# Will this change to a Trainium2 kernel pass its check?

The kernel runs 3 model parts in a row (switch, bloom560, glmedge) on the 8 cores of one Trainium2 chip. It is written with Tile and Bass and kept as a source tree under src/, which a build step joins into one file. The check builds it, runs it in the instruction-level simulator with the race detector on, and compares the outputs with a reference. The source before the change passes.

## The change

~~~diff
--- a/src/bloom560/load.py
+++ b/src/bloom560/load.py
@@ -28,7 +28,7 @@
         tile = getattr(k.a, f"wu2_{c}")
         k.stream.load(tile, tile[:], w[:, c, :])
 def load_down(k, chunks):
-    w = k.ins["bloom560_w_down"][:, :].rearrange("(c k p) f -> c p k f", p=128, k=4)
+    w = k.ins["bloom560_w_down"][:, :].rearrange("(c p k) f -> c p k f", p=128, k=4)
     tiles = {c: getattr(k.a, f"wd2_{c}") for c in chunks}
     return {c: k.stream.load(tile, tile[:], w[c, :, :, :]) for c, tile in tiles.items()}
 def load_row_biases(k):
--- a/src/bloom560/mlp.py
+++ b/src/bloom560/mlp.py
@@ -14,10 +14,10 @@
                 if g == 0:
                     ready[t][0].wait(nc.tensor, ready[t][1])
                 w = getattr(a, f"wu2_{t}")
-                last = nc.tensor.matmul(bank[:, 128 * (m % 4) : 128 * (m % 4) + 128], w[:, 128 * m : 128 * m + 128], a.h3t[:, t, :], start=t == 0, stop=t == KT - 1)
+                last = nc.tensor.matmul(bank[:, 128 * (m % 4) : 128 * (m % 4) + 128], w[:, 512 * g + m % 4 : 512 * g + 512 : 4], a.h3t[:, t, :], start=t == 0, stop=t == KT - 1)
         pe.wait(s, pe(last))
         for m in range(4 * g, 4 * g + 4):
-            last = s.activation(a.hid2[:, m, :], bank[:, 128 * (m % 4) : 128 * (m % 4) + 128], ACTF.Gelu_apprx_tanh, bias=turned(a, "bloom560_b_up", m))
+            last = s.activation(a.hid2[:, m, :], bank[:, 128 * (m % 4) : 128 * (m % 4) + 128], ACTF.Gelu_apprx_tanh, bias=turned(a, "bloom560_b_up", 8 * (m % 4) + g))
         ticks.append(act(last))
     return ticks
 def down(k, ticks, late):
--- a/src/bloom560/sections.py
+++ b/src/bloom560/sections.py
@@ -22,7 +22,7 @@
 def attend(k):
     with section(
         k, "bloom_attention",
-        pe="ps ident vrows wraw2 ba2 wext2 bx2 wqkv2 zall2_0 zall2_1 vt2 qa2 qb2 k2 p2 pt2 v2 nat2 zeros",
+        pe="ps ident vrows vquads wraw2 ba2 wext2 bx2 wqkv2 zall2_0 zall2_1 vt2 qa2 qb2 k2 p2 pt2 v2 nat2 zeros",
         act="ps zeros bias2 qa2 vt2 v2 s2 negm2 p2 pt2 mix2",
         dve="ps cols bias2 qa2 qb2 k2 v2 alibi2 negm2 s2 pt2 rec2 nat2 mix2",
         pool="strip3",
--- a/src/common/columns.py
+++ b/src/common/columns.py
@@ -1,17 +1,20 @@
 from src.common.arena import BF
-TURNED = (("bloom560_b_up", 32), ("bloom560_b_q", 1), ("bloom560_b_k", 1), ("bloom560_b_v", 1))
-AT, NT = {}, 0
-for _name, _n in TURNED:
-    AT[_name] = NT
-    NT += _n
+QUADS, ROWS = "bloom560_b_up", ("bloom560_b_q", "bloom560_b_k", "bloom560_b_v")
+AT = {QUADS: 0} | {name: 32 + i for i, name in enumerate(ROWS)}
+NT = 32 + len(ROWS)
 def direct(k, tile, name, n, first=0, rows=128):
     vec = k.ins[name][:]
     return k.stream.load(tile, tile[0:rows, 0:n], vec[first : first + rows * n].rearrange("(p c) -> p c", c=n))
 def load_turned(k):
-    rows = k.a.vrows
-    return [k.stream.load(rows, rows[AT[name] : AT[name] + n, :], k.ins[name][:].rearrange("(c p) -> c p", p=128)) for name, n in TURNED]
+    a, st, ins = k.a, k.stream, k.ins
+    for i, name in enumerate(ROWS):
+        st.load(a.vrows, a.vrows[i : i + 1, :], ins[name][:].unsqueeze(0))
+    st.load(a.vquads, a.vquads[0:8, :], ins[QUADS][:].rearrange("(c f) -> c f", c=8))
 def turn(k, out):
-    return k.nc.tensor.transpose(out.bitcast(BF)[:, 0:NT], k.a.vrows[0:NT, :], k.a.ident[0:NT, 0:NT])
+    a, t, n, out = k.a, k.nc.tensor, len(ROWS), out.bitcast(BF)
+    for i in range(4):
+        t.transpose(out[:, 8 * i : 8 * i + 8], a.vquads[0:8, i::4], a.ident[0:8, 0:8])
+    return t.transpose(out[:, 32:NT], a.vrows[0:n, :], a.ident[0:n, 0:n])
 def turned(a, name, i=0):
     return a.cols[:, AT[name] + i : AT[name] + i + 1]
 
--- a/src/common/constants.py
+++ b/src/common/constants.py
@@ -4,7 +4,7 @@
 from src.common.kernel import ALU
 PLAN = stack(
     C0,
-    ("vrows", [128], BF),
+    ("vrows", [128], BF), ("vquads", [512], BF),
     ("cols", [NT], F32),
     ("ga1", [6], BF), ("gm1", [6], BF), ("ga1f", [6], F32), ("gm1f", [6], F32),
     ("ident", [128], BF),
--- a/src/glmedge/load.py
+++ b/src/glmedge/load.py
@@ -8,7 +8,7 @@
         got[name] = [st.load(tile, tile[:, h, :, :], w[h, :, :, :]) for h in range(2)]
     return got
 def load_down(k):
-    w = k.ins["glmedge_w_down"][:, :].rearrange("(k p) f -> p k f", p=128)
+    w = k.ins["glmedge_w_down"][:, :].rearrange("(p k) f -> p k f", p=128)
     for i in range(0, 6, 2):
         k.stream.load(k.a.wd3, k.a.wd3[:, i : i + 2, :], w[:, i : i + 2, :])
 
--- a/src/glmedge/mlp.py
+++ b/src/glmedge/mlp.py
@@ -46,7 +46,7 @@
                 out = a.bank(3 + 2 * i + first // 4)[:, 128 * (m % 4) : 128 * (m % 4) + 128]
                 for t in range(KT):
                     act.wait(nc.tensor, turned[i or t // 4])
-                    last = nc.tensor.matmul(out, w[:, 0, t, 128 * m : 128 * m + 128], a.x4[:, t, :], start=t == 0, stop=t == KT - 1)
+                    last = nc.tensor.matmul(out, w[:, 0, t, m::FT], a.x4[:, t, :], start=t == 0, stop=t == KT - 1)
             tick = pe(last)
             pe.wait(v if i else s, tick)
             lo, hi = 128 * first, 128 * (first + n)
--- a/src/switch/experts.py
+++ b/src/switch/experts.py
@@ -22,9 +22,9 @@
     def arriving():
         for t, (c, tick) in enumerate(ready):
             c.wait(nc.tensor, tick)
-            yield a.w_e_gate[:, t, 0:128], a.hc[:, t, :]
+            yield a.w_e_gate[:, t, 0::FT], a.hc[:, t, :]
     for m in range(FT):
-        out, cols = a.bank((5, 6, 4, 7)[m % 4]), slice(128 * m, 128 * m + 128)
+        out, cols = a.bank((5, 6, 4, 7)[m % 4]), slice(m, None, FT)
         if m >= 4:
             dve.wait(nc.tensor, ticks[m - 4])
         if m:
--- a/src/switch/load.py
+++ b/src/switch/load.py
@@ -16,8 +16,7 @@
     k.stream.load(k.a.xo, k.a.xo[:], src(k.ins["switch_x"], k.pid_sp * (32 * D), (256 * D, 4), (D, 32), (1, D)))
 def load_expert(k, name):
     tile = getattr(k.a, f"w_e_{name}")
-    order = "e (k p) f -> p (e k) f" if name == "down" else "e (p k) f -> p (e k) f"
-    w = k.ins[f"switch_w_{name}"][bass.ds(k.pid_sp, 1), :, :].rearrange(order, p=128)
+    w = k.ins[f"switch_w_{name}"][bass.ds(k.pid_sp, 1), :, :].rearrange("e (p k) f -> p (e k) f", p=128)
     n = tile.shape[1] // 3
     return [k.stream.load(tile, tile[:, n * i : n * i + n, :], w[:, n * i : n * i + n, :]) for i in range(3)]
 
~~~

## Review

The diff adds the tile vquads to PLAN in src/common/constants.py and rewrites load_turned and turn in src/common/columns.py. Who names vrows, load_turned, turn, turned and direct in src/, and where are the loads and transposes called?

~~~text
$ grep -rnE 'vrows|vquads|load_turned|[^a-z_]turn\(|turned\(|TURNED|[^A-Z]NT[^A-Z]|direct\(|PLAN|C0' src
src/main.py:27:    arena = Arena(tc, constants.PLAN, switch_plan.PLAN, switch_plan.ROUTE, switch_plan.FALLBACK, bloom_plan.PLAN, glm_plan.PLAN)
src/bloom560/sections.py:25:        pe="ps ident vrows wraw2 ba2 wext2 bx2 wqkv2 zall2_0 zall2_1 vt2 qa2 qb2 k2 p2 pt2 v2 nat2 zeros",
src/bloom560/mlp.py:20:            last = s.activation(a.hid2[:, m, :], bank[:, 128 * (m % 4) : 128 * (m % 4) + 128], ACTF.Gelu_apprx_tanh, bias=turned(a, "bloom560_b_up", m))
src/bloom560/plan.py:2:PLAN = {
src/bloom560/attention.py:1:from src.bloom560.qkv import K, Q, TURNED, V, Projection
src/bloom560/attention.py:20:            self.wait_for(1, TURNED)
src/bloom560/attention.py:22:    def turn(self, u, *only):
src/bloom560/attention.py:25:        super().turn(u, *only)
src/bloom560/attention.py:28:            self.wait_for(u // 8, TURNED)
src/bloom560/prepare.py:45:    pe.wait(v, pe(columns.turn(k, a.bank(7))))
src/bloom560/prepare.py:46:    cols = dve(v.tensor_copy(a.cols[:], a.bank(7).bitcast(BF)[:, 0 : columns.NT]))
src/bloom560/load.py:12:        columns.direct(k, ext, name, 6, first=768, rows=42)
src/bloom560/load.py:17:        columns.direct(k, tile, name, 6)
src/bloom560/load.py:19:        columns.direct(k, tile, name, 8)
src/bloom560/qkv.py:4:Q, K, V, TURNED = range(4)
src/bloom560/qkv.py:33:    def turn(self):
src/bloom560/qkv.py:37:        vt = a.bank(self.banks[TURNED], dtype=BF)[:, 0:512]
src/bloom560/qkv.py:42:        self.ticks[TURNED] = [(k.act, k.act(nc.scalar.copy(out, vt.rearrange("p (i h e) -> p i h e", i=4, h=2))))]
src/switch/sections.py:24:        got_c = columns.direct(k, a.ga1, "switch_g_a", 6)
src/switch/sections.py:41:                x.turn(i // 2)
src/switch/sections.py:47:        columns.direct(k, a.gm1, "switch_g_m", 6)
src/switch/sections.py:67:                x.turn(i // 2)
src/switch/sections.py:74:        columns.load_turned(k)
src/switch/sections.py:116:        route.turn(k, route.receiver(k))
src/switch/route.py:60:def turn(k, ready):
src/switch/front.py:5:TURNED = (0, 4, 5)
src/switch/front.py:35:    def turn(self, j):
src/switch/front.py:44:                last = nc.tensor.transpose(a.bank(TURNED[c // 2], dtype=BF)[:, at : at + 128], a.x1all[:, i, c::KT], a.ident[:])
src/switch/front.py:52:            out, in_, g = a.h1t[:, c, 512 * n : 512 * n + 512], a.bank(TURNED[b], dtype=BF)[:, 512 * (c % 2) :][:, 0:512], a.ga1f[:, c : c + 1]
src/switch/plan.py:5:PLAN = {
src/switch/attention.py:27:    def turn(self, u, *only):
src/switch/attention.py:30:        super().turn(u, *only)
src/common/arena.py:8:C0 = 206_848
src/common/constants.py:2:from src.common.arena import BF, C0, F32, stack
src/common/constants.py:5:PLAN = stack(
src/common/constants.py:6:    C0,
src/common/constants.py:7:    ("vrows", [128], BF),
src/common/constants.py:8:    ("cols", [NT], F32),
src/common/columns.py:2:TURNED = (("bloom560_b_up", 32), ("bloom560_b_q", 1), ("bloom560_b_k", 1), ("bloom560_b_v", 1))
src/common/columns.py:3:AT, NT = {}, 0
(57 lines in all)
~~~

The grep showed the turned bank filled at src/bloom560/prepare.py:45, load_turned called at src/switch/sections.py:74, and PLAN stacked from C0 = 206_848 in src/common/arena.py:8; hazards are a constants area that outgrows SBUF, and a load wait that now misses. How does arena.py place tiles, and what limit does it check?

~~~text
$ cat -n src/common/arena.py | sed -n '1,70p'
1	from concourse import mybir
2	BF, F32, I32 = mybir.dt.bfloat16, mybir.dt.float32, mybir.dt.int32
3	SIZE = {BF: 2, F32: 4, I32: 4}
4	BYTES = 210_944
5	W0 = 0
6	WD2, WU2, WO2, WQ2 = 0, 65_536, 131_072, 147_456
7	A0 = 158_208
8	C0 = 206_848
9	def nbytes(free, dtype):
10	    n = SIZE[dtype]
11	    for x in free:
12	        n *= x
13	    return n
14	class Arena:
15	    def __init__(self, tc, *plans):
16	        nc = tc.nc
17	        nc.alloc_sbuf_tensor("arena", [128, BYTES], mybir.dt.uint8)
18	        base = nc.sbuf_base - BYTES
19	        self.plan = {}
20	        for plan in plans:
21	            for name, (offset, free, dtype) in plan.items():
22	                assert name not in self.plan and offset % 32 == 0 and offset + nbytes(free, dtype) <= BYTES, name
23	                self.plan[name] = (offset, free, dtype)
24	                setattr(self, name, nc.alloc_sbuf_tensor_at(name, [128, *free], dtype, offset=base + offset))
25	        self.ps = nc.alloc_psum_tensor("ps", [128, 4096], F32)
26	    def first_column(self, name):
27	        column = getattr(self, name)[:]
28	        while len(column.shape) > 2:
29	            column = column[:, 0]
30	        return column[:, 0:1]
31	    def bank(self, b, n=1, dtype=F32):
32	        view = self.ps[:, 512 * b : 512 * (b + n)]
33	        return view if dtype == F32 else view.bitcast(dtype)
34	def stack(base, *items, end=BYTES):
35	    plan, at = {}, base
36	    for name, free, dtype in items:
37	        plan[name] = (at, free, dtype)
38	        at += -(-nbytes(free, dtype) // 32) * 32
39	    assert at <= end, (items[-1][0], at, end)
40	    return plan
~~~

arena.py:4, 8, 38 and 39 showed the limit: the stack from C0 = 206_848 must end at or below BYTES = 210_944, each item rounded up to 32 bytes. From the constants.py hunk, what are the sizes of PLAN's items, and so does another [512] BF fit?

~~~text
$ cat -n src/common/constants.py | sed -n '1,60p'
1	import concourse.bass as bass
2	from src.common.arena import BF, C0, F32, stack
3	from src.common.columns import NT
4	from src.common.kernel import ALU
5	PLAN = stack(
6	    C0,
7	    ("vrows", [128], BF),
8	    ("cols", [NT], F32),
9	    ("ga1", [6], BF), ("gm1", [6], BF), ("ga1f", [6], F32), ("gm1f", [6], F32),
10	    ("ident", [128], BF),
11	    ("flip", [128], BF),
12	    ("below", [128], BF),
13	    ("blocks", [128], BF),
14	    ("ones", [128], BF),
15	    ("zeros", [512], BF),
16	    ("same16", [16], BF),
17	    ("side", [4], F32),
18	    ("sides", [2], F32),
19	)
20	ALL = "side ident flip below blocks ones zeros count pos16 counti"
21	def ramp(k, tile, fill, compare, pattern, base=0, step=1):
22	    return k.nc.gpsimd.affine_select(out=tile, in_=tile, pattern=pattern, compare_op=compare, fill=fill, base=base, channel_multiplier=step)
23	def begin(k):
24	    a, g, pool = k.a, k.nc.gpsimd, k.pool
25	    g.memset(a.zeros[:], 0.0)
26	    g.memset(a.side[:], 1.0)
27	    pool.wait(g, pool(g.memset(a.ident[:], 0.0)))
28	    ramp(k, a.ident[:], 1.0, ALU.not_equal, [[-1, 128]])
29	    for i in range(3):
30	        base, step = (-64, 1) if i == 1 else (63, -1)
31	        last = ramp(k, a.side[:, i : i + 1], 0.0, ALU.is_ge, [[0, 1]], base=base, step=step)
32	    return pool(last)
33	def build(k):
34	    a, g, pool = k.a, k.nc.gpsimd, k.pool
35	    for tile in (a.flip, a.below, a.blocks):
36	        g.memset(tile[:], 0.0)
37	    early = pool(g.memset(a.ones[:], 1.0))
38	    pool.wait(g, early)
39	    ramp(k, a.flip[:], 1.0, ALU.not_equal, [[1, 128]], base=-127)
40	    ramp(k, a.below[:], 1.0, ALU.is_ge, [[-1, 128]])
41	    ramp(k, a.blocks[:], 0.0625, ALU.is_ge, [[-16, 8], [0, 16]])
42	    g.iota(a.counti[:, 0:192], pattern=[[1, 192]], base=0, channel_multiplier=0)
43	    pool.wait(g, pool(g.iota(a.counti[:, 192:256], pattern=[[1, 64]], base=128, channel_multiplier=0)))
44	    pool.wait(g, pool(g.tensor_copy(a.count[:], a.counti[:])))
45	    pool.wait(g, pool(g.iota(a.counti[:, 0:32], pattern=[[16, 2], [1, 16]], base=0, channel_multiplier=0)))
46	    pool.wait(g, pool(g.tensor_copy(a.pos16[:].rearrange("p a j -> p (a j)"), a.counti[:, 0:32])))
47	    return pool(g.iota(a.counti[:, 0:1], pattern=[[0, 1]], base=0, channel_multiplier=1))
48	def sides(k, early):
49	    k.pool.wait(k.nc.vector, early)
50	    return k.dve(k.nc.vector.tensor_copy(k.a.sides[:], k.a.side[:, bass.ds(k.half, 2)]))
51	def build_rows(k):
52	    a, v, dve = k.a, k.nc.vector, k.dve
53	    dve.wait(v, dve(v.tensor_scalar(a.counti[:, 0:1], a.counti[:, 0:1], 15, None, op0=ALU.bitwise_and)))
54	    dve.wait(v, dve(v.tensor_copy(a.row16[:, 0:1], a.counti[:, 0:1])))
55	    v.tensor_scalar(a.same16[:], a.count[:, 0:16], a.row16[:, 0:1], None, op0=ALU.is_equal)
56	    return dve(v.tensor_scalar(a.row16[:, 1:2], a.row16[:, 0:1], 16.0, None, op0=ALU.add))
~~~

constants.py:5-19 with vquads added and NT = 35 totals 256+1024+160+32+32+32+32+5*256+1024+32+32+32 = 3968 bytes, so the stack ends at 210_816, within BYTES = 210_944; whether another plan places tiles above the old end 209_792 is open. From the earlier hit at prepare.py:45, what wait precedes the transposes?

~~~text
$ cat -n src/bloom560/prepare.py | sed -n '1,60p'
1	from src.bloom560.config import BIG, KIN
2	from src.common import columns
3	from src.common.arena import BF
4	from src.common.kernel import ACTF, ALU
5	def zero(k):
6	    a, g = k.a, k.nc.gpsimd
7	    for tile in (a.gx2, a.bx2):
8	        g.memset(tile[:], 0.0)
9	    return k.pool(g.memset(a.wext2[:, :, 4:6, :], 0.0))
10	def pad(k):
11	    a, v = k.a, k.nc.vector
12	    k.act.wait(v, k.act.n)
13	    v.memset(a.qa2[64:128, :], 0.0)
14	    v.memset(a.qb2[0:64, :], 0.0)
15	    k.dve(v.memset(a.v2[:, :, :, 64:65], 1.0))
16	def alongside(k):
17	    a, g, v, s, pool, dve, act = k.a, k.nc.gpsimd, k.nc.vector, k.nc.scalar, k.pool, k.dve, k.act
18	    ints = a.alibi2[:, 1, :].bitcast(a.counti.dtype)
19	    pool.wait(v, pool(g.iota(ints, pattern=[[1, 1024]], base=-896, channel_multiplier=-1)))
20	    dve.wait(v, dve(v.tensor_scalar_mul(a.alibi2[:, 0, :], ints, a.slope2[:, 0:1])))
21	    yield
22	    scaled = dve(v.tensor_scalar_mul(a.alibi2[:, 1, :], ints, a.slope2[:, 1:2]))
23	    yield
24	    dve.wait(g, scaled)
25	    for h in range(2):
26	        out = a.alibi2[:, h, :]
27	        last = g.affine_select(out=out, in_=out, pattern=[[-1, 1024]], compare_op=ALU.is_ge, fill=-BIG, base=896, channel_multiplier=1)
28	    pool(last)
29	    for f, b in ((a.ga2f, a.ga2), (a.gx2f, a.gx2), (a.gm2f, a.gm2)):
30	        v.tensor_copy(f[:], b[:])
31	    cast = dve(v.tensor_copy(a.bm2f[:], a.bm2[:]))
32	    dve.wait(s, cast)
33	    dve.wait(v, cast)
34	    scaled = None
35	    for t in range(KIN + 1):
36	        if scaled is not None:
37	            act.wait(v, scaled)
38	            out = a.wqkv2[0:43, t - 1, :, :]
39	            dve(v.scalar_tensor_tensor(out, a.wext2[0:43, :, t - 1, :], a.gx2f[0:43, t - 1 : t], out, op0=ALU.mult, op1=ALU.add))
40	        if t < KIN:
41	            scaled = act(s.activation(a.wqkv2[:, t, :, :], a.wraw2[:, :, t, :], ACTF.Copy, scale=a.ga2f[:, t : t + 1]))
42	        yield
43	def biases(k):
44	    nc, a, v, pe, dve = k.nc, k.a, k.nc.vector, k.pe, k.dve
45	    pe.wait(v, pe(columns.turn(k, a.bank(7))))
46	    cols = dve(v.tensor_copy(a.cols[:], a.bank(7).bitcast(BF)[:, 0 : columns.NT]))
47	    dve.wait(nc.tensor, cols)
48	    pad(k)
49	    for m in range(3):
50	        out = a.bank(7)[:, m : m + 1]
51	        for t in range(KIN):
52	            nc.tensor.matmul(out, a.wraw2[:, m, t, :], a.ba2[:, t : t + 1], start=t == 0, stop=False)
53	        for t in range(KIN):
54	            last = nc.tensor.matmul(out, a.wext2[0:43, m, t, :], a.bx2[0:43, t : t + 1], start=False, stop=t == KIN - 1)
55	    pe.wait(v, pe(last))
56	    dve.wait(v, cols)
57	    at = columns.AT["bloom560_b_q"]
58	    dve.wait(v, dve(v.tensor_tensor(a.bias2[:, 0:3], a.bank(7)[:, 0:3], a.cols[:, at : at + 3], op=ALU.add)))
59	    return dve(v.tensor_scalar(a.bias2[:, 3:4], a.bias2[:, 0:1], 0.125, None, op0=ALU.mult))
~~~

The first grep gave src/switch/sections.py:74 as the caller of load_turned. Is the list it returns used by any wait in the lines around that load?

~~~text
$ cat -n src/switch/sections.py | sed -n '50,120p'
50	        x.square(4)
51	        k.dve.wait(nc.vector, gain)
52	        x.out(0, 1)
53	        x.square(5)
54	        x.rstd(2)
55	        x.out(0, 0)
56	        x.out(0, 2)
57	        landed(nc.tensor, got_w[qkv.K])
58	        first_k = qkv.project(k, qkv.K, 0, x)
59	        landed(nc.tensor, got_w[qkv.Q])
60	        first_q = qkv.project(k, qkv.Q, 0, x)
61	        x.square(6)
62	        x.square(7)
63	        x.rstd(3)
64	        for i in range(4, 8):
65	            x.scale(i)
66	            if i % 2:
67	                x.turn(i // 2)
68	        k.dve.wait(nc.gpsimd, k.dve.n)
69	        ones = k.pool(nc.gpsimd.memset(a.v1[:, :, :, 64:65], 1.0))
70	        late = constants.build(k)
71	        zeros = k.pool(nc.gpsimd.memset(a.mix1[:], 0.0))
72	        bloom_load.load_qkv(k, prepare.zero(k))
73	        bloom_load.load_vectors(k)
74	        columns.load_turned(k)
75	        keys = [qkv.keys(k, 0, first_k, on_act=True)]
76	        for b in range(3):
77	            x.out(1, b)
78	        landed(nc.tensor, got_w[qkv.V])
79	        keys[0][0].wait(nc.tensor, keys[0][1])
80	        qkv.project_v(k, 0, x, range(2))
81	        second_k = qkv.project(k, qkv.K, 1, x)
82	        queries = qkv.queries(k, 0, first_q, on_act=True)
83	        k.dve.wait(nc.vector, sides)
84	        own = qkv.own(k, 0, queries)
85	        first_v = qkv.project_v(k, 0, x, range(2, 4))
86	        keys.append(qkv.keys(k, 1, second_k, on_act=True))
87	        first_v = qkv.values(k, 0, first_v, ones)
88	        for ticket in got_b:
89	            nc.vector.wait_ge(*ticket)
90	        k.pool.wait(nc.vector, zeros)
91	        k.pool.wait(nc.scalar, zeros)
92	        k.pool.wait(nc.tensor, late)
93	        attention.Attention(k, x, ones, {0: [*keys, (k.dve, own)], 1: [(k.act, first_v)]}).run()
94	def dispatch(k):
95	    a = k.a
96	    with section(
97	        k, "switch_dispatch",
98	        pe="ps ident selg compact xo got1 wo1 sel h1 zeros below mown mexp ones mall blocks nrowb",
99	        act="ps zeros junk_s rr h1",
100	        dve="ps gown gownf mown rank sel pos16 selg gall mall mine mexp nrow nrowb cnt ncmax row16 same16 counti gm1 gm1f val compact count comb expand h1 rr",
101	    ):
102	        route.sender(k)
103	        route.counts(k)
104	        finished(k, k.dve, "flag")
105	        constants.build_rows(k)
106	        k.dve(k.nc.vector.tensor_copy(a.gm1f[:], a.gm1[:]))
107	        outproj.begin(k)
108	        rest(k, "mix1")
109	        bloom_load.load_up(k, (0, 1))
110	        touch(k, pe="wo1", act="sent", dve="h1", bank=6, spare=5)
111	        warm(k, 6, 3)
112	        ticks = outproj.project(k)
113	        outproj.select(k, ticks)
114	        finished(k, k.act, "sent")
115	        finished(k, k.dve, "sent")
116	        route.turn(k, route.receiver(k))
117	def expert(k):
118	    nc, a = k.nc, k.a
119	    with section(
120	        k, "switch_experts",
~~~

prepare.py:45 shows only the wait of the vector engine after turn, and sections.py:74 discards load_turned's list, so the load is guarded elsewhere. From arena.py:8 and the Arena arguments in main.py:27, which plans place bytes above 206_848?

~~~text
$ grep -rnE 'stack\(|end=|C0|BYTES|20[6-9]_[0-9]{3}|210_|2[0-9]{5}|A0|def (section|touch|landed|rest|finished|load)\(|strip3' src
src/bloom560/sections.py:28:        pool="strip3",
src/bloom560/sections.py:75:        finished(k, k.dve, *"ps st2 mv2 shift2 z3 h3t gm2f bm2f junk3 r3 strip3 w3g z4".split())
src/bloom560/plan.py:1:from src.common.arena import A0, BF, F32, W0, WD2, WO2, WQ2, WU2, stack
src/bloom560/plan.py:5:    **stack(WO2, ("wo2", [8, 1024], BF)),
src/bloom560/plan.py:6:    **stack(WQ2, ("wraw2", [3, 6, 128], BF), ("wqkv2", [6, 3, 128], BF), end=A0),
src/bloom560/plan.py:7:    **stack(WU2 + 16_384, ("wext2", [3, 6, 128], BF), end=WU2 + 21_504),
src/bloom560/plan.py:8:    **stack(W0 + 40_960, ("s2", [2, 1024], F32), ("p2", [2, 1024], BF), ("pt2", [2, 1024], BF), end=W0 + 57_344),
src/bloom560/plan.py:9:    **stack(W0 + 57_344, ("alibi2", [2, 1024], F32), end=WU2),
src/bloom560/plan.py:10:    **stack(
src/bloom560/plan.py:11:        A0,
src/bloom560/plan.py:13:        ("vt2", [1024], BF), ("v2", [8, 2, 65], BF), ("nat2", [4, 64], BF), end=A0 + 22_016,
src/bloom560/plan.py:15:    **stack(A0 + 22_016, ("zall2_0", [8, 6, 64], BF), ("zall2_1", [8, 6, 64], BF), ("mix2", [8, 128], BF), ("got2", [8, 128], BF)),
src/bloom560/plan.py:16:    **stack(A0 + 22_016, ("hid2", [32, 128], BF), ("h3t", [8, 128], BF), ("z3", [1024], BF)),
src/bloom560/plan.py:17:    **stack(A0 + 38_944, ("y1b", [1024], BF), ("brow2", [2, 1024], BF), end=A0 + 45_088),
src/bloom560/plan.py:18:    **stack(
src/bloom560/plan.py:19:        A0 + 47_136,
src/bloom560/plan.py:21:        ("gm2", [8], BF), ("bm2", [8], BF), ("gm2f", [8], F32), ("bm2f", [8], F32), ("negm2", [16], F32), ("rec2", [8], F32), ("bias2", [4], F32), ("st2", [4, 6], F32), ("mv2", [2], F32), ("shift2", [1], F32), end=A0 + 48_160,
src/switch/plan.py:1:from src.common.arena import A0, BF, F32, I32, WD2, WU2, stack
src/switch/plan.py:6:    **stack(E0, ("w_e_gate", [6, 1536], BF), ("w_e_up", [6, 1536], BF), ("w_e_down", [12, 768], BF), end=WU2),
src/switch/plan.py:7:    **stack(N0, ("w_raw", [3, 6, 192], BF)),
src/switch/plan.py:8:    **stack(N0 + 11_520, ("wo1", [8, 768], BF), end=WU2 + 65_536),
src/switch/plan.py:9:    **stack(WU2 + 28_672, ("xo", [768], BF)),
src/switch/plan.py:10:    **stack(WU2 + 30_720, ("bias_a", [1920], BF), ("bias_b", [1408], BF), end=N0),
src/switch/plan.py:11:    **stack(A0, ("x1all", [8, 768], BF), ("h1t", [6, 1024], BF)),
src/switch/plan.py:12:    **stack(A0, ("s1", [2, 1024], F32), ("p1", [2, 1024], BF), ("nat1", [4, 64], BF)),
src/switch/plan.py:13:    **stack(WU2 + 24_576, ("pt1", [2, 1024], BF)),
src/switch/plan.py:14:    **stack(A0 + 45_088, ("qf1", [1024], BF), end=A0 + 48_160),
src/switch/plan.py:15:    **stack(A0 + 24_576, ("qa1", [1024], BF), ("k1", [1024], BF), ("v1", [8, 2, 65], BF), ("qb1", [512], BF), ("mix1", [8, 128], BF), ("got1", [8, 128], BF)),
src/switch/plan.py:16:    **stack(
src/switch/plan.py:17:        A0 + 35_872,
src/switch/plan.py:21:    **stack(WU2 + 21_504, ("junk_v", [768], BF), ("junk_s", [768], BF)),
src/switch/plan.py:22:    **stack(
src/switch/plan.py:23:        A0,
src/switch/plan.py:25:        ("back", [2, 768], BF), ("relu1", [2, SLOTS], F32), end=A0 + 22_016,
src/switch/plan.py:27:    **stack(
src/switch/plan.py:28:        A0 + 48_160,
src/switch/plan.py:29:        ("r1", [8], F32), ("negm1", [12], F32), ("rec1", [4], F32), ("rr", [2], F32), end=A0 + 48_640,
src/switch/plan.py:32:FALLBACK = stack(
src/switch/plan.py:33:    A0 + 18_912,
src/switch/plan.py:35:    ("fhid", [128], BF), ("fgate", [1], F32), ("fterm", [2, 768], BF), end=A0 + 35_872,
(74 lines in all)
~~~

Listed plan lines place no tile above C0: src/switch/plan.py:29 ends at A0+48_640, which is 206_848; the glmedge plan was not shown. plan.py:35 names a FALLBACK tile fhid. Who else reads the reordered expert, up and down weights, in which column order?

~~~text
$ grep -rnE 'fhid|w_e_|wd3|wd2_|wu2_|hid2|hid4|[^A-Z]FT[^A-Z]|load_expert|load_down|def (section|finished|load|landed)\(|def rest\(' src
src/bloom560/config.py:2:KT, KIN, FT = D // 128, DIN // 128, F // 128
src/bloom560/sections.py:39:        load.load_down(k, range(4))
src/bloom560/sections.py:45:        pe="ps zeros ones brow2 ident y0b got2 wo2 z3 h3t hid2 y1b " + " ".join(f"wd2_{i}" for i in range(8)),
src/bloom560/sections.py:46:        act="ps zeros mv2 shift2 z3 h3t gm2f bm2f hid2 cols r3 gate3",
src/bloom560/sections.py:50:        touch(k, pe="wo2 wu2_0 wu2_3 wu2_6 wu2_2 wu2_7 wd2_0 wd2_1", act="hid2", dve="z3 h3t")
src/bloom560/sections.py:52:        late = load.load_down(k, range(4, 8))
src/bloom560/sections.py:62:        finished(k, k.pe, *(f"wu2_{i}" for i in range(8)))
src/bloom560/sections.py:64:        glm_load.load_down(k)
src/bloom560/mlp.py:1:from src.bloom560.config import FT, KT
src/bloom560/mlp.py:8:    for g in range(FT // 4):
src/bloom560/mlp.py:16:                w = getattr(a, f"wu2_{t}")
src/bloom560/mlp.py:20:            last = s.activation(a.hid2[:, m, :], bank[:, 128 * (m % 4) : 128 * (m % 4) + 128], ACTF.Gelu_apprx_tanh, bias=turned(a, "bloom560_b_up", m))
src/bloom560/mlp.py:28:        for m in range(FT):
src/bloom560/mlp.py:32:            w = getattr(a, f"wd2_{m // 4}")
src/bloom560/mlp.py:33:            last = nc.tensor.matmul(a.ps[:, lo:hi], a.hid2[:, m, :], w[:, m % 4, lo:hi], start=False, stop=m == FT - 1, skip_group_check=True)
src/bloom560/plan.py:3:    **{f"wd2_{c}": (WD2 + 8192 * c, [4, 1024], BF) for c in range(8)},
src/bloom560/plan.py:4:    **{f"wu2_{c}": (WU2 + 8192 * c, [4096], BF) for c in range(8)},
src/bloom560/plan.py:16:    **stack(A0 + 22_016, ("hid2", [32, 128], BF), ("h3t", [8, 128], BF), ("z3", [1024], BF)),
src/bloom560/load.py:28:        tile = getattr(k.a, f"wu2_{c}")
src/bloom560/load.py:30:def load_down(k, chunks):
src/bloom560/load.py:32:    tiles = {c: getattr(k.a, f"wd2_{c}") for c in chunks}
src/switch/experts.py:2:from src.switch.config import FT, KT, SLOTS
src/switch/experts.py:25:            yield a.w_e_gate[:, t, 0:128], a.hc[:, t, :]
src/switch/experts.py:26:    for m in range(FT):
src/switch/experts.py:31:            chain(nc, out[:, 0:SLOTS], ((a.w_e_gate[:, t, cols], a.hc[:, t, :]) for t in range(KT)))
src/switch/experts.py:35:        tick = pe(chain(nc, out[:, 256 : 256 + SLOTS], ((a.w_e_up[:, t, cols], a.hc[:, t, :]) for t in range(KT))))
src/switch/experts.py:49:        for m in range(FT):
src/switch/experts.py:53:            last = nc.tensor.matmul(first, a.hid1[:, m, 0:128], a.w_e_down[:, m, lo:hi], start=m == 0, stop=m == FT - 1)
src/switch/experts.py:56:        for m in range(FT):
src/switch/experts.py:58:            last = nc.tensor.matmul(part, a.hid1[:, m, 128:192], a.w_e_down[:, m, lo:hi], start=m < 2, stop=m >= FT - 2)
src/switch/experts.py:64:    dve.wait(nc.tensor, hid[FT - 1])
src/switch/fallback.py:4:from src.switch.config import E, FT, KT
src/switch/fallback.py:18:    for m in range(FT):
src/switch/fallback.py:26:        nc.vector.tensor_tensor(a.fhid[:], a.frelu[:], out[:, 128:256], op=ALU.mult)
src/switch/fallback.py:28:            nc.tensor.matmul(a.ps[:, 2048 + lo : 2048 + hi], a.fhid[:], a.fd[:, lo:hi], start=m == 0, stop=m == FT - 1)
src/switch/sections.py:48:        load.load_expert(k, "gate")
src/switch/sections.py:49:        load.load_expert(k, "up")
src/switch/sections.py:121:        pe="ps sent_in compact hc w_e_gate w_e_up hid1 w_e_down expand eo zeros",
src/switch/sections.py:130:        got_down = load.load_expert(k, "down")
src/switch/plan.py:6:    **stack(E0, ("w_e_gate", [6, 1536], BF), ("w_e_up", [6, 1536], BF), ("w_e_down", [12, 768], BF), end=WU2),
(57 lines in all)
~~~

Every printed reader is consistent or separate: experts.py:31 and 35 share cols, experts.py:53 and 58 index w_e_down by m, fallback.py:28 uses its own fd. Open is the load wait behind the section entry "vrows vquads" in the sections.py hunk. Where in src/common are section, stream and finished defined?

~~~text
$ grep -rnE '^(class|def) |    def |tile_|semaphore|sem\b|wait_ge|dma_start|add_dep' src/common
src/common/norm.py:3:def rstd(nc, out, var, eps):
src/common/norm.py:6:def mean_square(nc, engine, junk, x, n, out):
src/common/norm.py:12:def ln_stats(nc, stats, mv, chunks, eps):
src/common/warm.py:2:def warm(k, bank, n):
src/common/warm.py:6:def touch(k, pe="", act="", dve="", bank=7, spare=6):
src/common/arena.py:9:def nbytes(free, dtype):
src/common/arena.py:14:class Arena:
src/common/arena.py:15:    def __init__(self, tc, *plans):
src/common/arena.py:26:    def first_column(self, name):
src/common/arena.py:31:    def bank(self, b, n=1, dtype=F32):
src/common/arena.py:34:def stack(base, *items, end=BYTES):
src/common/stream.py:2:class Stream:
src/common/stream.py:3:    def __init__(self, tc):
src/common/stream.py:5:        self.ring = [tc.alloc_semaphore(f"load{i}") for i in range(RING)]
src/common/stream.py:7:    def reset(self):
src/common/stream.py:9:    def load(self, tensor, out, in_):
src/common/stream.py:12:        sem = self.ring[i]
src/common/stream.py:14:            self.queue.wait_ge(sem, self.counts[i])
src/common/stream.py:15:        self.queue.dma_start(out=out, in_=in_).then_inc(sem, 16)
src/common/stream.py:17:        self.done.setdefault((sem, self.counts[i]), []).append(tensor[:])
src/common/stream.py:18:        return sem, self.counts[i]
src/common/stream.py:19:def landed(engine, *tickets):
src/common/stream.py:20:    for sem, count in tickets:
src/common/stream.py:21:        engine.wait_ge(sem, count)
src/common/stream.py:22:def rest(k, name):
src/common/order.py:2:class Counter:
src/common/order.py:3:    def __init__(self, tc, name, engine):
src/common/order.py:4:        self.sem, self.engine, self.n = tc.alloc_semaphore(name), engine, 0
src/common/order.py:6:    def __call__(self, ins, by=1):
src/common/order.py:7:        ins.then_inc(self.sem, by)
src/common/order.py:10:    def wait(self, engine, tick):
src/common/order.py:12:            engine.wait_ge(self.sem, tick)
src/common/order.py:14:    def reset(self):
src/common/order.py:16:def finished(k, counter, *names):
src/common/order.py:17:    k.early.setdefault((counter.sem, counter.n), []).extend(getattr(k.a, x)[:] for x in names)
src/common/order.py:19:def section(k, name, **uses):
src/common/order.py:25:    with k.tc.tile_critical(name=name, done=done):
src/common/order.py:30:            done.setdefault((c.sem, c.n), []).extend(getattr(k.a, x)[:] for x in names.split())
src/common/constants.py:21:def ramp(k, tile, fill, compare, pattern, base=0, step=1):
src/common/constants.py:23:def begin(k):
(95 lines in all)
~~~

The grep located section at src/common/order.py:19 and load at src/common/stream.py:9, where each load records its tensor in done. Next the glmedge hunks: what are the weight shapes, FT, the down reads and the plan offsets there?

~~~text
$ grep -rnE 'stack\(|A0|W[0-9DUGO]|wd3|FT|w_gate|w_up|w_down|hid|getattr|matmul|rearrange|F =|x4|lo, hi|first' src/glmedge
src/glmedge/config.py:1:D, R, F = 2048, 1024, 768
src/glmedge/config.py:2:KT, FT = R // 128, F // 128
src/glmedge/sections.py:8:        pe="ps w3g w3u x4n x4 own3 y1b hid3 wd3 zeros ident",
src/glmedge/sections.py:9:        act="ps zeros gate3 part3_1 x4",
src/glmedge/sections.py:10:        dve="ps gate3 hid3 part3_1",
src/glmedge/sections.py:13:        touched = touch(k, pe="w3g own3 y1b", act="x4 gate3", dve="part3_0", spare=4)
src/glmedge/mlp.py:5:from src.glmedge.config import FT, KT
src/glmedge/mlp.py:33:            last = nc.tensor.transpose(out[:, 128 * t : 128 * t + 128], a.x4n[:, 4 * half + t :: KT], a.ident[:])
src/glmedge/mlp.py:35:        ticks.append(act(nc.scalar.copy(a.x4[:, 4 * half : 4 * half + 4, :], out.rearrange("p (k r) -> p k r", k=4))))
src/glmedge/mlp.py:39:    hid = a.hid3[:].rearrange("p m t -> p (m t)")
src/glmedge/mlp.py:42:        for first, n in ((0, 4), (4, 2)):
src/glmedge/mlp.py:43:            if first:
src/glmedge/mlp.py:45:            for m in range(first, first + n):
src/glmedge/mlp.py:46:                out = a.bank(3 + 2 * i + first // 4)[:, 128 * (m % 4) : 128 * (m % 4) + 128]
src/glmedge/mlp.py:49:                    last = nc.tensor.matmul(out, w[:, 0, t, 128 * m : 128 * m + 128], a.x4[:, t, :], start=t == 0, stop=t == KT - 1)
src/glmedge/mlp.py:52:            lo, hi = 128 * first, 128 * (first + n)
src/glmedge/mlp.py:54:                gate = act(s.activation(a.gate3[:, lo:hi], a.bank(3 + first // 4)[:, 0 : hi - lo], ACTF.Silu))
src/glmedge/mlp.py:57:                ticks.append(dve(v.tensor_tensor(hid[:, lo:hi], a.gate3[:, lo:hi], a.bank(5 + first // 4)[:, 0 : hi - lo], op=ALU.mult)))
src/glmedge/mlp.py:62:        k.nc.tensor.matmul(a.bank(BANKS[n]), a.own3[0:32, :], a.y1b[0:32, 512 * (n % 2) : 512 * (n % 2) + 512], start=True, stop=False)
src/glmedge/mlp.py:63:def down(k, hid):
src/glmedge/mlp.py:66:        for m in range(FT):
src/glmedge/mlp.py:67:            k.dve.wait(nc.tensor, hid[m // 4])
src/glmedge/mlp.py:68:            last = nc.tensor.matmul(a.bank(BANKS[n]), a.hid3[:, m, :], a.wd3[:, m, 512 * n : 512 * n + 512], start=False, stop=m == FT - 1)
src/glmedge/mlp.py:80:        tick = pe(nc.tensor.matmul(out, a.same16[:], parts[:, cols], start=True, stop=True))
src/glmedge/front.py:20:    first = dve(mean_square(nc, v, a.junk3[:], a.y1b[:, lo:mid], R, a.r3[:, 0:1]))
src/glmedge/front.py:22:    dve.wait(v, first)
src/glmedge/plan.py:1:from src.common.arena import A0, BF, F32, WO2, WU2, stack
src/glmedge/plan.py:3:    **stack(WO2, ("w3g", [2, 8, 768], BF), ("w3u", [2, 8, 768], BF), end=A0 + 22_016),
src/glmedge/plan.py:4:    **stack(WU2, ("wd3", [6, 2048], BF)),
src/glmedge/plan.py:5:    **stack(A0 + 22_016, ("part3_0", [1024], BF), ("part3_1", [1024], BF), ("parts3_0", [1024], BF), ("parts3_1", [1024], BF)),
src/glmedge/plan.py:6:    **stack(A0 + 22_016, ("z4", [1024], BF)),
src/glmedge/plan.py:7:    **stack(WU2 + 24_576, ("y2all_0", [1024], BF), ("y2all_1", [1024], BF), ("y2_0", [1024], BF), ("y2_1", [1024], BF)),
src/glmedge/plan.py:8:    **stack(A0 + 30_208, ("hid3", [6, 128], BF), ("gate3", [768], F32), ("x4", [8, 128], BF), ("junk3", [512], BF), end=A0 + 38_400),
src/glmedge/plan.py:9:    **stack(A0 + 45_088, ("x4n", [1024], BF)),
src/glmedge/plan.py:10:    **stack(
src/glmedge/plan.py:11:        A0 + 38_400,
src/glmedge/plan.py:13:        end=A0 + 38_944,
src/glmedge/plan.py:15:    **stack(A0 + 48_160, ("strip3", [240], BF)),
src/glmedge/load.py:3:    return [st.load(a.g3, a.g3[:, h, :], g[1024 * h : 1024 * h + 1024].rearrange("(p k) -> p k", p=128)) for h in range(2)]
src/glmedge/load.py:7:        w = k.ins[f"glmedge_w_{name}"][:, :].rearrange("(h p k) f -> h p k f", h=2, p=128)
(42 lines in all)
~~~

Glmedge has FT = 6 and widths 768, mlp.py:68 reads wd3 by m, and strip3 (480 bytes at A0+48_160) ends at 206_848, so the printed plan lines stay below C0. From order.py:19, how does a section hand over loads and uses?

~~~text
$ cat -n src/common/order.py | sed -n '1,50p'
1	from contextlib import contextmanager
2	class Counter:
3	    def __init__(self, tc, name, engine):
4	        self.sem, self.engine, self.n = tc.alloc_semaphore(name), engine, 0
5	        self.seen = {}
6	    def __call__(self, ins, by=1):
7	        ins.then_inc(self.sem, by)
8	        self.n += by
9	        return self.n
10	    def wait(self, engine, tick):
11	        if tick > self.seen.get(engine, 0):
12	            engine.wait_ge(self.sem, tick)
13	            self.seen[engine] = tick
14	    def reset(self):
15	        self.n, self.seen = 0, {}
16	def finished(k, counter, *names):
17	    k.early.setdefault((counter.sem, counter.n), []).extend(getattr(k.a, x)[:] for x in names)
18	@contextmanager
19	def section(k, name, **uses):
20	    counters = dict(pe=k.pe, act=k.act, dve=k.dve, pool=k.pool)
21	    for c in counters.values():
22	        c.reset()
23	    k.stream.reset()
24	    k.early, done = {}, {}
25	    with k.tc.tile_critical(name=name, done=done):
26	        yield
27	        for which, names in uses.items():
28	            c = counters[which]
29	            assert c.n, (name, which)
30	            done.setdefault((c.sem, c.n), []).extend(getattr(k.a, x)[:] for x in names.split())
31	        for key, tensors in (*k.early.items(), *k.stream.done.items()):
32	            done.setdefault(key, []).extend(tensors)
~~~

order.py:25-32 shows it: listed uses and stream.done loads are handed to tile_critical with semaphore counts, so both the load of vquads and its listed use are handed over. Open is the library's stance on unsqueeze and on step slices given to matmul and transpose. Which files and lines define or restrict those?

~~~text
$ grep -rnE 'def (unsqueeze|transpose|matmul|_matmul[a-z_]*|__getitem__)\(|[Ss]tationary|slice.*(step|indices)|contiguous.*(matmul|transpose|weights)' lib/concourse
(library or docs, not printed)
~~~

That grep pointed to bass_primitives_rust.pyi:720 and 732 for matmul and transpose; unsqueeze was not among the 40 lines shown. Does the library define unsqueeze, and call it with 0 on DRAM views?

~~~text
$ grep -rnE 'def unsqueeze|unsqueeze\(0\)|unsqueeze\(axis=0\)' lib/concourse
(library or docs, not printed)
~~~

The last result answered yes for the method and no for the usage: lib/concourse/ap.pyi, line 76, declares unsqueeze with an integer axis, while no library line calls it with 0. The question for the check is whether the regrouped weight columns, the new tile vquads and the five transposes leave the outputs equal to the reference.

## Verdict

1. The change regroups hidden units in three MLPs and splits the turned bias load into vrows and vquads.
2. Memory: constants.py:5-19 with vquads totals 3968 bytes from 206_848, ending at 210_816, below 210_944 (arena.py:4, 39). The printed plan lines end at or below 206_848 (switch/plan.py:29, glmedge/plan.py:15); some plan lines were not printed.
3. Load against transposes: stream.py:17 records each loaded tensor and order.py:31-32 hands it to tile_critical. The pe list of bloom_attention now names vquads. The number of loads stays four. The library's use of done was not read.
4. prepare.py:45 waits on the last transpose; the earlier four stand ahead on the same tensor engine. Columns 0-31 and 32-34 are written, covering NT = 35 at prepare.py:46.
5. Bloom values: column 8*j+g of cols holds b_up[512g+4p+j], the up slice takes 512g+4p+j, and the down load puts row 512c+4p+k against hid2 index 4c+k (mlp.py:33). They agree.
6. Switch and glmedge: widths 1536 and 768 with FT 12 and 6 give hidden unit FT*p+m, matched by the "(p k)" down loads (experts.py:53, 58; glmedge/mlp.py:68). fallback.py:28 reads fd instead.
7. The risk that weighs most is a stride or unsqueeze refused by the build: front.py:44 already transposes strided input and ap.pyi:76 declares unsqueeze; strided weights in matmul remain open, likely accepted.

Forecast: passes.

## The check

~~~text
tile_stack_switch_bloom560_glmedge.py: 40 modules, 1745 lines
Relative error of output 0 in the simulator: 4.139e-03
Relative error of output 1 in the simulator: 6.875e-03
Relative error of output 2 in the simulator: 7.987e-03
1 passed
~~~

## What the pass rests on

The check answered that the outputs stay equal within 7.987e-03 and that one test passed. From the turn hunk and prepare.py:45, one tick of the pe counter now covers five transposes where it covered one. What are the exact lines of turn, and which transpose carries the returned instruction?

~~~text
$ cat -n src/common/columns.py | sed -n '1,24p'
1	from src.common.arena import BF
2	QUADS, ROWS = "bloom560_b_up", ("bloom560_b_q", "bloom560_b_k", "bloom560_b_v")
3	AT = {QUADS: 0} | {name: 32 + i for i, name in enumerate(ROWS)}
4	NT = 32 + len(ROWS)
5	def direct(k, tile, name, n, first=0, rows=128):
6	    vec = k.ins[name][:]
7	    return k.stream.load(tile, tile[0:rows, 0:n], vec[first : first + rows * n].rearrange("(p c) -> p c", c=n))
8	def load_turned(k):
9	    a, st, ins = k.a, k.stream, k.ins
10	    for i, name in enumerate(ROWS):
11	        st.load(a.vrows, a.vrows[i : i + 1, :], ins[name][:].unsqueeze(0))
12	    st.load(a.vquads, a.vquads[0:8, :], ins[QUADS][:].rearrange("(c f) -> c f", c=8))
13	def turn(k, out):
14	    a, t, n, out = k.a, k.nc.tensor, len(ROWS), out.bitcast(BF)
15	    for i in range(4):
16	        t.transpose(out[:, 8 * i : 8 * i + 8], a.vquads[0:8, i::4], a.ident[0:8, 0:8])
17	    return t.transpose(out[:, 32:NT], a.vrows[0:n, :], a.ident[0:n, 0:n])
18	def turned(a, name, i=0):
19	    return a.cols[:, AT[name] + i : AT[name] + i + 1]
~~~

columns.py:17 returns the transpose of vrows, which stands last of the five, so the tick of prepare.py:45 rides on it. Before moving that tick to the first transpose, how does the race detector order two engines, and under which names does it report?

~~~text
$ grep -rnE 'RaceCondition|race detector|happens.before|vector clock' docs
(library or docs, not printed)
~~~

By docs 02-psum.md:206, the race detector raises PsumBankConflict when two engines access one bank and quadrant with nothing to order them, whichever bytes they touch. What comes out when the vrows transpose goes first, it is returned for the tick, and the four vquads transposes follow it without a tick?

The tick taken at prepare.py:45 from the transpose that turn returns (columns.py:17) belongs to the last of five transposes into bank 7, so the single wait at prepare.py:45 orders all five before the copy into cols at prepare.py:46. The patch keeps all five transposes and all bytes, but issues the vrows transpose first and returns it. The four vquads transposes then have nothing that orders them before the vector engine's read of bank 7, so the race detector should report PsumBankConflict or RaceCondition on bank 7 between the tensor and vector engines.

~~~diff
--- a/src/common/columns.py
+++ b/src/common/columns.py
@@ -12,9 +12,10 @@
     st.load(a.vquads, a.vquads[0:8, :], ins[QUADS][:].rearrange("(c f) -> c f", c=8))
 def turn(k, out):
     a, t, n, out = k.a, k.nc.tensor, len(ROWS), out.bitcast(BF)
+    early = t.transpose(out[:, 32:NT], a.vrows[0:n, :], a.ident[0:n, 0:n])
     for i in range(4):
         t.transpose(out[:, 8 * i : 8 * i + 8], a.vquads[0:8, i::4], a.ident[0:8, 0:8])
-    return t.transpose(out[:, 32:NT], a.vrows[0:n, :], a.ident[0:n, 0:n])
+    return early
 def turned(a, name, i=0):
     return a.cols[:, AT[name] + i : AT[name] + i + 1]
 
~~~

The build should succeed and the run should fail with a data race: PsumBankConflict, or else RaceCondition, on bank 7 between a tensor engine transpose from columns.py and the vector engine's tensor_copy at prepare.py:46.

~~~text
tile_stack_switch_bloom560_glmedge.py: 40 modules, 1746 lines
E   concourse.bass_interp.WorkerRaceCondition: Worker process crashed during simulation: 1 (exit code 1), 2 (exit code 1), 3 (exit code 1), 4 (exit code 1), 5 (exit code 1), 6 (exit code 1), 7 (exit code 1), 8 (exit code 1)
E   Worker 1 raised bass_rust.PsumBankConflict: PSUM bank conflict (core 0): DVE READ(ps) and the earlier PE WRITE(ps) both use PSUM bank 7, partitions 0-31, and nothing orders them: the earlier instruction is PE instruction #667 and engine DVE is only synchronized with PE instructions through #663. Two engines may not access one 2048-byte PSUM bank within the same 32-partition quadrant at the same time, reads included and whether or not their bytes overlap (here partitions 0-127 on PE and 0-127 on DVE): the bank is one single-ported RAM per partition and the hardware does not arbitrate. On trn2 the NEFF runs to completion and NRT reports TRAINIUM_NC_ERROR_TYPE_PSUM_COLLISION (NRT_EXEC_COMPLETED_WITH_ERR, code 1004), a colliding read can return corrupted data and a colliding Activation or DVE write is mostly dropped; measured for every pairing of a PE write, an Activation read or write and a DVE read or write in one block, clean across quadrants and across banks. Order the two with a semaphore wait, or put them on different banks. (neuron-cc's scheduler fences such pairs, in a pass c
E   Prior Instruction I-2019 :  PE Matmult out=[dt.bfloat16@ps_set+7192:[[8192, 128], [1, 8]]] in=[dt.bfloat16@timed_kernel/ident_101_set:[[128, 8], [1, 8]], dt.bfloat16@timed_kernel/vquads_95_set+3:[[512, 8], [4, 128]]] start_tensor_calc=True stop_tensor_calc=True is_transpose=True tile_size=(32, 128) tile_position=(0, 0)  layer=timed_kernel
E   Current Instruction I-2021 : DVE TensorCopy wait:S[pe]>=93 out=[dt.float32@timed_kernel/cols_96_set:[[35, 128], [1, 35]]] in=[dt.bfloat16@ps_set+7168:[[8192, 128], [1, 35]]]  update:S[dve]++1 layer=timed_kernel
E   Prior WRITE AP: PhysicalAccessPattern(ap=[[8192, 128], [1, 8]], offset=7192, dtype=dt.bfloat16, dynamic_ap_info=None, memref='ps', memsetref='ps_set', shape_register=None, bass_ap=None)
E   Current READ AP: PhysicalAccessPattern(ap=[[8192, 128], [1, 35]], offset=7168, dtype=dt.bfloat16, dynamic_ap_info=None, memref='ps', memsetref='ps_set', shape_register=None, bass_ap=None)
E   Prior Instruction Traceback:
E     File "test_sim_stack_switch_bloom560_glmedge.py", line 1161, in test_tile_stack_switch_bloom560_glmedge
E       _rtest()
E     File "test_sim_stack_switch_bloom560_glmedge.py", line 867, in test_tile_stack_switch_bloom560_glmedge
E       _ret = tile_stack_switch_bloom560_glmedge_kernel(tc, ins, outs)
E     File "src/main.py:29, in tile_stack_switch_bloom560_glmedge_kernel
E       schedule__run(k)
E     File "src/schedule.py:23, in schedule__run
E       bloom560_sections__attend(k)
E     File "src/bloom560/sections.py:32, in bloom560_sections__attend
E       biases = bloom560_prepare__biases(k)
E     File "src/bloom560/prepare.py:45, in bloom560_prepare__biases
E       pe.wait(v, pe(common_columns__turn(k, a.bank(7))))
E     File "src/common/columns.py:17, in common_columns__turn
E       t.transpose(out[:, 8 * i : 8 * i + 8], a.vquads[0:8, i::4], a.ident[0:8, 0:8])
E   Current Instruction Traceback:
E     File "test_sim_stack_switch_bloom560_glmedge.py", line 1161, in test_tile_stack_switch_bloom560_glmedge
E       _rtest()
E     File "test_sim_stack_switch_bloom560_glmedge.py", line 867, in test_tile_stack_switch_bloom560_glmedge
E       _ret = tile_stack_switch_bloom560_glmedge_kernel(tc, ins, outs)
E     File "src/main.py:29, in tile_stack_switch_bloom560_glmedge_kernel
E       schedule__run(k)
E     File "src/schedule.py:23, in schedule__run
E       bloom560_sections__attend(k)
E     File "src/bloom560/sections.py:32, in bloom560_sections__attend
E       biases = bloom560_prepare__biases(k)
E     File "src/bloom560/prepare.py:46, in bloom560_prepare__biases
E       cols = dve(v.tensor_copy(a.cols[:], a.bank(7).bitcast(common_arena__BF)[:, 0 : common_columns__NT]))
E   (The other workers' errors are in this exception's `raised`, and on stderr.)
1 failed
~~~

## Why

In src/common/columns.py, turn issues four transposes of vquads and then one of vrows into PSUM bank 7 and returns the last. The pe tick that the vector engine awaits at src/bloom560/prepare.py:45 comes from that fifth transpose, and the copy into cols follows; this version passed. With the vrows transpose issued first and returned for the tick, the run raised PsumBankConflict on bank 7: the vector engine was synchronized with the tensor engine only through #663, and the conflicting vquads transpose was #667. For bloom560, the passing run bears out the regrouped columns and the load of vquads only together; no run isolates them.

In these runs the copy out of bank 7 held where its awaited tick came from the last transpose that turn issued, and failed where four transposes followed that tick.

Read before the verdict: src/common/arena.py:1-70, src/common/constants.py:1-60, src/bloom560/prepare.py:1-60, src/switch/sections.py:50-120, src/common/order.py:1-50.
